# Will this change to a Trainium2 kernel pass its check?

The kernel runs 3 model parts in a row (bertl, olmo1, exaone) on the 8 cores of one Trainium2 chip. It is written with Tile and Bass and kept as a source tree under src/, which a build step joins into one file. The check builds it, runs it in the instruction-level simulator with the race detector on, and compares the outputs with a reference. The source before the change passes.

## The change

~~~diff
--- a/src/bertl/load.py
+++ b/src/bertl/load.py
@@ -10,15 +10,16 @@
     ins = inputs(cx)
     tokens = ins["x"].rearrange("(j p) d -> j p d", p=P)
     for j in range(SEGMENTS * TILES):
-        cx.stream.load(f"b_x.{j}", tokens[j])
+        cx.stream.load(f"b_x.{j}", tokens[j], short=False)
         if j == TILES - 1:
             for n in "qkv":
-                cx.stream.load(f"b_w{n}", rows(ins[f"w_{n}"], KD))
+                cx.stream.load(f"b_w{n}", rows(ins[f"w_{n}"], KD), short=False)
             columns(cx, "b_qvec16", VEC, {n: ins[n] for n in ("b_q", "b_k", "b_v")})
     columns(cx, "b_fvec16", VEC, {n: ins[n] for n in ("b_up", "g_a", "b_a")})
 def o_weights(cx):
     ins = inputs(cx)
-    cx.stream.load("b_wo", ins["w_o"].rearrange("(r p) n -> p r n", p=P))
+    blocks = ins["w_o"].rearrange("(r p) n -> r p n", p=P)
+    cx.stream.load("b_wo", *[((slice(None), r), blocks[r]) for r in range(CORES)])
     for n in ("g_a", "b_a", "g_m", "b_m"):
         cx.stream.load("b_" + n.replace("_", ""), ins[n].partition_broadcast(MINE))
 def ffn_weights(cx):
--- a/src/common/stream.py
+++ b/src/common/stream.py
@@ -22,7 +22,7 @@
             self.pace(section)
             for part in parts:
                 at, src = part if isinstance(part, tuple) else ((slice(None),), part)
-                self.cx.nc.sync.dma_start(out=t[at], in_=src, max_dma_last_dim=SHORT if self.paced and short else None).then_inc(sem, 16)
+                self.cx.nc.sync.dma_start(out=t[at], in_=src, max_dma_last_dim=SHORT if short else None).then_inc(sem, 16)
         return t
 def columns(cx, name, at, vecs):
     parts = []
--- a/src/olmo1/finish.py
+++ b/src/olmo1/finish.py
@@ -17,7 +17,7 @@
             nc.vector.tensor_tensor(y1_in(cx, j)[:OWN, at], bank[:], cx.t["o_rows"][:, j - 1, at], ALU.add)
         else:
             y1 = cx.arena.slot("o_sum")[:OWN, :]
-            (nc.vector.tensor_copy, nc.scalar.copy)[n % 2](y1, bank[:])
+            nc.scalar.copy(y1, bank[:])
             cx.ex.gather(cx.y1[:, :, at], y1, "R i n -> S R i n")
     if j:
         tile = y1_in(cx, j)
--- a/src/schedule.py
+++ b/src/schedule.py
@@ -47,8 +47,8 @@
     warm(cx, 7)
     consts.build(cx)
     b_load.first(cx)
+    b_load.o_weights(cx)
     o_load.qkv_weights(cx)
-    b_load.o_weights(cx)
     b_load.ffn_weights(cx)
     o_load.tables(cx)
     o_load.vectors(cx)
@@ -94,18 +94,17 @@
     f0, n0 = b_finish.run(cx, 0), o_entry.norm(cx, 0)
     cx.enter("d1")
     d1 = b_ffn.down(cx, 1, ("act", "act"))
-    for stage in (f0, d1, f0, n0, d1, d1, n0):
+    for stage in (f0, d1, f0, n0, d1, n0, d1):
         lead(stage, 1)
     cx.enter("qa")
     qkv0 = o_entry.qkv(cx, 0)
     lead(qkv0, 1)
     o_load.o_weights(cx)
     o_load.gate_weights(cx, 1)
-    lead(qkv0, 6)
+    drain(qkv0)
     f1, n1 = b_finish.run(cx, 1), o_entry.norm(cx, 1)
     lead(f1, 2)
     lead(n1, 1)
-    drain(qkv0)
     cx.enter("qb")
     a0 = o_attention.run(cx, (0,))
     lead(a0, 1)
@@ -181,7 +180,7 @@
     yield from wait(2)
     for stage in (e_oproj.norm, e_ffn.gate, e_ffn.down):
         yield from stage(cx)
-    yield from wait(3)
+    yield from wait(4)
     yield from e_ffn.finish(cx)
 def wait(pieces):
     for _ in range(pieces):
~~~

## Review

The change reorders loads in src/schedule.py, splits the b_wo load into parts, and makes SHORT independent of paced in src/common/stream.py. How do load, pace and the semaphore count treat a load of several parts?

~~~text
$ cat -n src/common/stream.py | sed -n '1,60p'
1	from concourse import mybir
2	from src.common.dims import P
3	RING = 12
4	SHORT = 512
5	def rows(ap, k):
6	    return ap.rearrange("(p k) n -> p k n", p=P, k=k)
7	class Stream:
8	    def __init__(self, cx):
9	        self.cx, self.turn, self.paced = cx, 0, None
10	        self.sems = [cx.tc.alloc_semaphore(f"load{i}") for i in range(RING)]
11	    def pace(self, section):
12	        if self.cx.last_pe is not None and self.paced is not self.cx.last_pe:
13	            self.paced = self.cx.last_pe
14	            info = mybir.DependencyInfo(mybir.DependencyClass.Sync, mybir.DependencyReason.DATA)
15	            ins = self.paced.ins if hasattr(self.paced, "then_inc") else self.paced
16	            self.cx.tc.add_manual_dep(section, ins.name, info, reason="pace")
17	    def load(self, name, *parts, short=True):
18	        t = self.cx.t[name] if name in self.cx.t else self.cx.new(name)
19	        sem = self.sems[self.turn % RING]
20	        self.turn += 1
21	        with self.cx.tc.tile_critical(name="load_" + name.replace(".", "_"), done={(sem, 16 * len(parts)): [t[:]]}) as section:
22	            self.pace(section)
23	            for part in parts:
24	                at, src = part if isinstance(part, tuple) else ((slice(None),), part)
25	                self.cx.nc.sync.dma_start(out=t[at], in_=src, max_dma_last_dim=SHORT if self.paced and short else None).then_inc(sem, 16)
26	        return t
27	def columns(cx, name, at, vecs):
28	    parts = []
29	    for n, vec in vecs.items():
30	        k = vec.shape[0] // P
31	        parts.append(((slice(None), slice(at[n], at[n] + k)), vec.rearrange("(p k) -> p k", p=P)))
32	    return cx.stream.load(name, *parts)
~~~

Each load takes the next of 12 semaphores, declares done at 16 times the number of parts, and issues its transfers on nc.sync; paced is None until a load finds a last_pe. Which loads and stages stand in what order in src/schedule.py?

~~~text
$ cat -n src/schedule.py | sed -n '1,75p'
1	from contextlib import ExitStack
2	from src.bertl import attention as b_attention
3	from src.bertl import ffn as b_ffn
4	from src.bertl import finish as b_finish
5	from src.bertl import load as b_load
6	from src.bertl import oproj as b_oproj
7	from src.bertl import plan as b_plan
8	from src.bertl import qkv as b_qkv
9	from src.common import act, consts, exchange, inbox
10	from src.common.context import Ctx
11	from src.common.dims import BF16, CORES, ENG
12	from src.common.matmul import warm
13	from src.common.order import drain, lead, some, weave
14	from src.exaone import attention as e_attention
15	from src.exaone import ffn as e_ffn
16	from src.exaone import keys as e_keys
17	from src.exaone import load as e_load
18	from src.exaone import oproj as e_oproj
19	from src.exaone import plan as e_plan
20	from src.exaone import qkv as e_qkv
21	from src.olmo1 import attention as o_attention
22	from src.olmo1 import entry as o_entry
23	from src.olmo1 import ffn as o_ffn
24	from src.olmo1 import finish as o_finish
25	from src.olmo1 import load as o_load
26	from src.olmo1 import norm as o_norm
27	from src.olmo1 import plan as o_plan
28	STAGES = ["start", "q0", "q1", "a1", "u0", "d0", "u1", "d1", "qa", "qb", "ab", "ga", "da", "gb0", "gb1", "gb2", "gb3", "db", "tail"]
29	RINGS = {"mm": [0, 1, 2], "up": [0, 1, 2, 5], "ln": [3, 4], "pv": [5], "sc": [3, 4], "tp": [6, 7], "l3": [5, 6, 7]}
30	IN_ORDER = {ENG.PE, ENG.Activation, ENG.DVE, ENG.Pool, ENG.SP}
31	def plan():
32	    return inbox.plan("start", "tail") + consts.plan("start", "tail") + b_plan.buffers() + o_plan.buffers() + e_plan.buffers()
33	def run(tc, ins, outs):
34	    with ExitStack() as stack:
35	        cx = Ctx(tc, ins, outs, stack, plan(), STAGES, RINGS)
36	        cx.y0 = [tc.nc.dram_tensor(f"y0_{s}", [CORES, 48, 1024], BF16) for s in range(2)]
37	        cx.y1 = tc.nc.dram_tensor("y1_0", [CORES, 16, 2048], BF16)
38	        drams = [d[:, :, :] for d in [*cx.y0, cx.y1]]
39	        stack.enter_context(exchange.opened(cx, inbox.SIZES, drams, 80))
40	        stack.enter_context(tc.manual_schedule(engines=IN_ORDER))
41	        first_layer(cx)
42	        second_layer(cx)
43	        both_last(cx)
44	def first_layer(cx):
45	    scalar, vector = cx.nc.scalar.copy, cx.nc.vector.tensor_copy
46	    act.want(cx, act.EXP)
47	    warm(cx, 7)
48	    consts.build(cx)
49	    b_load.first(cx)
50	    o_load.qkv_weights(cx)
51	    b_load.o_weights(cx)
52	    b_load.ffn_weights(cx)
53	    o_load.tables(cx)
54	    o_load.vectors(cx)
55	    cx.core = cx.nc.gpsimd.partition_id()
56	    b_load.residuals(cx, 0)
57	    b_load.residuals(cx, 1)
58	    consts.build_mine(cx)
59	    o_load.constants(cx)
60	    cx.enter("q0")
61	    qkv0 = b_qkv.run(cx, 0)
62	    lead(qkv0, 3)
63	    b_load.vectors(cx, "qvec", vector)
64	    drain(qkv0)
65	    cx.enter("q1")
66	    weave(b_attention.run(cx, 0), b_qkv.run(cx, 1))
67	    cx.enter("a1")
68	    drain(b_attention.run(cx, 1))
69	    b_load.vectors(cx, "fvec", scalar)
70	    drain(b_oproj.project(cx, 0))
71	    norm0, project1, norm1 = b_oproj.finish(cx, 0), b_oproj.project(cx, 1), b_oproj.finish(cx, 1)
72	    lead(norm0, 1)
73	    drain(o_load.turn_tables(cx))
74	    cx.enter("u0")
75	    drain(norm0, project1)
~~~

The listing ends at line 75 of the schedule; the diff moves the drain(qkv0) of the qa stage up, ahead of f1 and n1. Which stages are interleaved in lines 76 to 155 of src/schedule.py?

~~~text
$ cat -n src/schedule.py | sed -n '76,155p'
76	    lead(norm1, 1)
77	    fold = o_load.fold_qkv_weights(cx)
78	    scalar(cx.new("o_vec")[:], cx.t["o_vec16"][:])
79	    lead(fold, 2)
80	    up0 = b_ffn.up(cx, 0)
81	    lead(up0, 2)
82	    drain(norm1)
83	    lead(up0, 2)
84	    o_load.gate_weights(cx, 0)
85	    drain(up0)
86	    cx.enter("d0")
87	    weave(b_ffn.down(cx, 0, ("dve", "act")), some(fold, 3))
88	    cx.enter("u1")
89	    up1 = b_ffn.up(cx, 1)
90	    weave(some(up1, 3), fold)
91	    drain(b_oproj.residual(cx, 0), b_oproj.residual(cx, 1), up1)
92	    act.want(cx, act.EXP)
93	def second_layer(cx):
94	    f0, n0 = b_finish.run(cx, 0), o_entry.norm(cx, 0)
95	    cx.enter("d1")
96	    d1 = b_ffn.down(cx, 1, ("act", "act"))
97	    for stage in (f0, d1, f0, n0, d1, d1, n0):
98	        lead(stage, 1)
99	    cx.enter("qa")
100	    qkv0 = o_entry.qkv(cx, 0)
101	    lead(qkv0, 1)
102	    o_load.o_weights(cx)
103	    o_load.gate_weights(cx, 1)
104	    lead(qkv0, 6)
105	    f1, n1 = b_finish.run(cx, 1), o_entry.norm(cx, 1)
106	    lead(f1, 2)
107	    lead(n1, 1)
108	    drain(qkv0)
109	    cx.enter("qb")
110	    a0 = o_attention.run(cx, (0,))
111	    lead(a0, 1)
112	    drain(n1, a0)
113	    qkv1, norm0 = o_entry.qkv(cx, 1), o_norm.run(cx, 0)
114	    lead(qkv1, 4)
115	    o_load.gate_weights(cx, 2)
116	    o_load.gate_weights(cx, 3)
117	    lead(qkv1, 2)
118	    lead(norm0, 2)
119	    drain(qkv1, norm0)
120	    cx.enter("ab")
121	    o_load.down_weights(cx, 0)
122	    a123, g0 = o_attention.run(cx, (1, 2, 3)), o_ffn.gate(cx, 0, ["ab", "ga", "ga", "ga"])
123	    lead(a123, 7)
124	    for _ in range(3):
125	        lead(g0, 1)
126	        lead(a123, 1)
127	    lead(g0, 1)
128	    cx.enter("ga")
129	    o_load.down_weights(cx, 1)
130	    e_load.past(cx, "k")
131	    lead(g0, 8)
132	    n1 = o_norm.run(cx, 1)
133	    lead(n1, 3)
134	    drain(g0, n1)
135	    e_load.vectors(cx)
136	    e_load.tables(cx)
137	    e_load.constants(cx)
138	def both_last(cx):
139	    cx.enter("da")
140	    d0, keys = o_ffn.down(cx, 0), e_keys.turn(cx)
141	    lead(d0, 2)
142	    weave(keys, d0)
143	    cx.enter("gb0")
144	    e_load.qkv_weights(cx)
145	    weave(second_group(cx), third_layer(cx))
146	    o_finish.store(cx, 3)
147	def second_group(cx):
148	    slots = ["gb0", "gb1", "gb2", "gb3"]
149	    gate = o_ffn.gate(cx, 1, slots)
150	    for s in range(4):
151	        for _ in range(4):
152	            next(gate)
153	            yield
154	        loads = {0: [lambda: e_load.past(cx, "v")], 1: [lambda: e_load.o_weights(cx)], 2: [lambda: e_load.gate_weights(cx, "gate")]}
155	        cx.enter((slots + ["db"])[s + 1])
~~~

The schedule does not show what one piece of o_finish holds. In src/olmo1/finish.py, which engine reads the bank, who reads o_sum, and what does the changed copy at line 20 replace?

~~~text
$ cat -n src/olmo1/finish.py | sed -n '1,60p'
1	from src.common import home
2	from src.common.consts import fold_rhs
3	from src.common.dims import ALU, CORES, OWN, P
4	from src.common.matmul import accumulate
5	from src.olmo1.plan import part_in, y1_in
6	def rows(cx):
7	    out = cx.new("o_rows")
8	    for j in range(3):
9	        cx.nc.sync.dma_start(out=out[:, j, :], in_=cx.t["o_x16.1"][j * OWN : (j + 1) * OWN, :])
10	def run(cx, j):
11	    nc = cx.nc
12	    for n in range(4):
13	        at = slice(n * 512, (n + 1) * 512)
14	        bank = cx.bank("mm", [OWN, 512])
15	        accumulate(cx, bank[:], [(fold_rhs(cx), part_in(cx, j)[:, at])])
16	        if j:
17	            nc.vector.tensor_tensor(y1_in(cx, j)[:OWN, at], bank[:], cx.t["o_rows"][:, j - 1, at], ALU.add)
18	        else:
19	            y1 = cx.arena.slot("o_sum")[:OWN, :]
20	            (nc.vector.tensor_copy, nc.scalar.copy)[n % 2](y1, bank[:])
21	            cx.ex.gather(cx.y1[:, :, at], y1, "R i n -> S R i n")
22	    if j:
23	        tile = y1_in(cx, j)
24	        home.send(cx, lambda r: tile[r * OWN : (r + 1) * OWN, :], tile[:OWN, :], tile)
25	    yield
26	def store(cx, j):
27	    out = cx.outs[1][j * P : (j + 1) * P, :]
28	    if j == 0:
29	        cx.nc.sync.dma_start(out=out.rearrange("(r i) n -> r i n", r=CORES), in_=cx.y1[:, :, :])
30	    else:
31	        cx.nc.sync.dma_start(out=out, in_=y1_in(cx, j))
~~~

The diff shows only part of src/bertl/load.py. Which pattern does the load of b_wo have before the change, and who else loads here?

~~~text
$ cat -n src/bertl/load.py | sed -n '1,60p'
1	from concourse import bass
2	from src.bertl.config import KD, KF, MINE, SEGMENTS, TILES
3	from src.bertl.plan import VEC
4	from src.common.consts import BIAS
5	from src.common.dims import CORES, OWN, P
6	from src.common.stream import columns, rows
7	def inputs(cx):
8	    return {k[6:]: v for k, v in cx.ins.items() if k.startswith("bertl_")}
9	def first(cx):
10	    ins = inputs(cx)
11	    tokens = ins["x"].rearrange("(j p) d -> j p d", p=P)
12	    for j in range(SEGMENTS * TILES):
13	        cx.stream.load(f"b_x.{j}", tokens[j])
14	        if j == TILES - 1:
15	            for n in "qkv":
16	                cx.stream.load(f"b_w{n}", rows(ins[f"w_{n}"], KD))
17	            columns(cx, "b_qvec16", VEC, {n: ins[n] for n in ("b_q", "b_k", "b_v")})
18	    columns(cx, "b_fvec16", VEC, {n: ins[n] for n in ("b_up", "g_a", "b_a")})
19	def o_weights(cx):
20	    ins = inputs(cx)
21	    cx.stream.load("b_wo", ins["w_o"].rearrange("(r p) n -> p r n", p=P))
22	    for n in ("g_a", "b_a", "g_m", "b_m"):
23	        cx.stream.load("b_" + n.replace("_", ""), ins[n].partition_broadcast(MINE))
24	def ffn_weights(cx):
25	    cx.stream.load("b_wup", rows(inputs(cx)["w_up"], KD))
26	    cx.stream.load("b_wdown", rows(inputs(cx)["w_down"], KF))
27	def vectors(cx, n, copy):
28	    copy(cx.new(f"b_{n}")[:], cx.t[f"b_{n}16"][:])
29	def residuals(cx, s):
30	    ins = inputs(cx)
31	    by_core = ins["x"].rearrange("(j c i) d -> j c i d", c=CORES, i=OWN)
32	    own, x1, queue = cx.new(f"b_xown.{s}"), cx.new(f"b_x1.{s}"), cx.nc.gpsimd
33	    for tile, n in ((own, "b_o"), (x1, "b_down")):
34	        queue.memset(tile[:], 0.0)
35	        queue.dma_start(out=tile[BIAS : BIAS + 1, :], in_=ins[n].unsqueeze(0))
36	    for j in range(TILES):
37	        src = by_core[s * TILES + j, bass.ds(cx.core, 1), :, :].squeeze(0)
38	        queue.dma_start(out=own[OWN * j : OWN * (j + 1), :], in_=src)
~~~

The stream lines showed paced set from cx.last_pe but not where that is set. In src/common/matmul.py, does warm go through accumulate, so that the loads of the start stage are paced or not?

~~~text
$ cat -n src/common/matmul.py | sed -n '1,45p'
1	from src.common.dims import BF16, P
2	def accumulate(cx, out, pairs, first=True, last=True):
3	    end = len(pairs) - 1
4	    for i, (lhsT, rhs) in enumerate(pairs):
5	        cx.last_pe = ins = cx.nc.tensor.matmul(out, lhsT, rhs, start=first and i == 0, stop=last and i == end)
6	    return ins
7	def side_by_side(cx, role, rows, chunks):
8	    stride = 32 if rows <= 32 else 64
9	    outs = []
10	    while len(outs) < chunks:
11	        bank = cx.bank(role, [P, 512])
12	        outs += [bank[at : at + rows, :] for at in range(0, P, stride)]
13	    return outs[:chunks]
14	def accumulate_chunks(cx, outs, steps):
15	    for i, (lhsT, rhs) in enumerate(steps):
16	        for n, out in enumerate(outs):
17	            cx.last_pe = cx.nc.tensor.matmul(out, lhsT, rhs(n), start=i == 0, stop=i == len(steps) - 1)
18	def warm(cx, n):
19	    zero = cx.new("warm")
20	    cx.nc.vector.memset(zero[:], 0.0)
21	    bank = cx.bank("mm", [P, 512])
22	    for i in range(n):
23	        cx.nc.tensor.matmul(bank[:], zero[:, :P], zero[:], start=i == 0, stop=i == n - 1)
24	def flip(cx, src, blocks, tokens, evacuate, group=8):
25	    per = min(blocks, 1024 // tokens, group)
26	    view = src.rearrange("t (p k) -> t k p", k=blocks)
27	    for k0 in range(0, blocks, per):
28	        n = min(per, blocks - k0)
29	        bank = cx.bank("tp", [P, per, tokens], dtype=BF16)
30	        for i in range(n):
31	            cx.nc.tensor.transpose(bank[:, i, :], view[:, k0 + i, :], cx.t["ident"][:tokens, :tokens])
32	        evacuate(bank[:, :n, :], k0, n)
~~~

warm sets no last_pe, so start loads are unpaced. The change swaps the last d1 and n0 pieces at line 97 of the schedule. In src/olmo1/entry.py, which banks and tiles do norm and qkv take, and how many pieces do they have?

~~~text
$ cat -n src/olmo1/entry.py | sed -n '1,78p'
1	from src.common.dims import ALU, CORES, OWN, P
2	from src.common.matmul import accumulate, flip
3	from src.common.norms import Layer
4	from src.common.softmax import turn
5	from src.olmo1.config import E, EPS, GROUPS, HEADS, KHALF, SCALE, own, span
6	from src.olmo1.plan import ROWS, normed_in
7	def norm(cx, g):
8	    nc, x = cx.nc, cx.t[f"b_y0.{g}"]
9	    norm = Layer(cx, f"o_n1.{g}")
10	    for i in range(2):
11	        norm.feed(x[:, i * 512 : (i + 1) * 512])
12	    norm.close(EPS)
13	    n, nT = cx.new(f"o_n.{g}"), cx.new(f"o_nT.{g}")
14	    norm.norm(n[:], x[:])
15	    yield
16	    def out(bank, k0, c):
17	        nc.vector.tensor_copy(nT[:, k0 : k0 + c, :], bank[:, :, ROWS - own(g) :])
18	        cx.ex.gather(normed_in(cx, g, k0 // c), nT[:, k0 : k0 + c, :], "R p k t -> S p R k t")
19	    flip(cx, n, KHALF, ROWS, out, group=KHALF // 2)
20	    yield
21	def by_sender(ap):
22	    return ap.rearrange("p (j r i) -> p r j i", r=CORES, i=OWN)
23	def gathered(ap):
24	    return ap.rearrange("p (r j i) -> p r j i", r=CORES, i=OWN)
25	def qkv(cx, g):
26	    nc, t, at = cx.nc, cx.t, span(g)
27	    if g == 0:
28	        for n in ("o_qT", "o_kT", "o_v"):
29	            cx.new(n)
30	    width = at.stop - at.start
31	    late = []
32	    for h in range(HEADS):
33	        banks = [cx.bank("up", [P, width]) for _ in "qkv"]
34	        for half in range(2):
35	            every = normed_in(cx, g, half)
36	            for part, (n, scale) in enumerate((("o_qT", SCALE), ("o_kT", 1.0), ("o_v", 1.0))):
37	                cols = slice((part * HEADS + h) * E, (part * HEADS + h + 1) * E)
38	                pairs = [(t["o_wqkv"][:, half * KHALF // 2 + k, cols], every[:, :, k, :]) for k in range(KHALF // 2)]
39	                accumulate(cx, banks[part][:], pairs, first=half == 0, last=half == 1)
40	                if half:
41	                    raw = cx.arena.slot("o_raw")[:, :width]
42	                    nc.scalar.mul(by_sender(raw), gathered(banks[part]), scale)
43	                    late.append((n, raw, h))
44	                yield
45	                if len(late) > 1:
46	                    place(cx, g, *late.pop(0))
47	    place(cx, g, *late.pop(0))
48	    yield
49	def place(cx, g, n, raw, h):
50	    t, at = cx.t, span(g)
51	    if n == "o_v":
52	        tiles = slice(GROUPS[g][0], GROUPS[g][-1] + 1)
53	        turn(cx, raw, t[n][:, tiles, h * E : (h + 1) * E], len(GROUPS[g]), cx.nc.scalar.copy)
54	    else:
55	        rotate(cx, raw, t[n][:, h, at], at)
56	def rotate(cx, raw, dst, at):
57	    v, t = cx.nc.vector, cx.t
58	    width = at.stop - at.start
59	    turned, scaled = (cx.arena.slot(n)[:, :width] for n in ("o_turn", "o_scaled"))
60	    swapped = cx.bank("sc", [P, width])
61	    cx.nc.tensor.matmul(swapped[:], t["o_swap"][:], raw, start=True, stop=True)
62	    v.tensor_tensor(scaled, raw, t["o_cos"][:, at], ALU.mult)
63	    v.tensor_tensor(turned, swapped[:], t["o_sin"][:, at], ALU.mult)
64	    v.tensor_tensor(dst, scaled, turned, ALU.add)
~~~

In src/bertl/finish.py, what do the pieces of run hold, and which banks and exchange operations do they take?

~~~text
$ cat -n src/bertl/finish.py | sed -n '1,60p'
1	from src.bertl.config import EPS, HALF, MINE, TILES
2	from src.bertl.plan import part_in
3	from src.common.consts import fold_window
4	from src.common.dims import CORES, OWN
5	from src.common.matmul import accumulate_chunks, side_by_side
6	from src.common.norms import Layer
7	def run(cx, s):
8	    t = cx.t
9	    norm, banks = Layer(cx, f"b_n2.{s}"), side_by_side(cx, "ln", MINE, 2)
10	    halves = [slice(n * HALF, (n + 1) * HALF) for n in range(2)]
11	    steps = [(t["resid"][:], lambda n: t[f"b_x1.{s}"][:, halves[n]])]
12	    steps += [(fold_window(cx, j, MINE), lambda n, j=j: part_in(cx, s, j)[:, halves[n]]) for j in range(TILES)]
13	    accumulate_chunks(cx, banks, steps)
14	    for bank in banks:
15	        norm.feed(bank)
16	    yield
17	    norm.close(EPS)
18	    z, y0 = cx.new(f"b_z.{s}"), cx.new(f"b_y0.{s}")
19	    for at, bank in zip(halves, banks):
20	        norm.centre(z[:, at], bank, t["b_gm"][:, at])
21	    for at in halves:
22	        norm.scale(y0[:, at], z[:, at], t["b_bm"][:, at])
23	    yield
24	def output(cx, s):
25	    cx.ex.gather(cx.y0[s][:, :, :], cx.t[f"b_y0.{s}"][:], "R p n -> S R p n")
26	def store(cx, s):
27	    out = cx.outs[0].rearrange("(s j r i) n -> s j r i n", s=2, r=CORES, i=OWN)
28	    for j in range(TILES):
29	        cx.nc.sync.dma_start(out=out[s, j], in_=cx.y0[s][:, OWN * j : OWN * (j + 1), :])
~~~

In src/bertl/ffn.py, what do the pieces of down hold, and how does it send b_part?

~~~text
$ cat -n src/bertl/ffn.py | sed -n '1,60p'
1	from src.bertl.config import HALF, KD, KF, N, PARTS, TILES
2	from src.bertl.plan import VEC, part_in, x1_in
3	from src.common.act import GELU, activation, want
4	from src.common.dims import ACT, CORES, OWN, P
5	from src.common.matmul import accumulate
6	def up(cx, s):
7	    t, hid = cx.t, cx.new(f"b_hid.{s}")
8	    w = t["b_wup"].rearrange("p k (m f) -> p k f m", f=KF)
9	    banks = [cx.bank("up", [P, N]) for _ in range(KF)]
10	    per = KD // PARTS
11	    for part in range(PARTS):
12	        x1 = x1_in(cx, s, part)
13	        for f, bank in enumerate(banks):
14	            pairs = [(w[:, part * per + k, f, :], x1[:, :, k, :]) for k in range(per)]
15	            if part < PARTS - 1:
16	                accumulate(cx, bank[:], pairs, first=part == 0, last=False)
17	            else:
18	                gelu(cx, bank, pairs, t[f"in_s{s}"], hid, f)
19	                yield
20	        if part < PARTS - 1:
21	            yield
22	def gelu(cx, bank, pairs, inbox, hid, f):
23	    t = cx.t
24	    bias = t["b_fvec"][:, VEC["b_up"] + f : VEC["b_up"] + f + 1]
25	    by_owner = hid[:, f, :].rearrange("p (j r i) -> p r j i", r=CORES, i=OWN)
26	    turned = lambda b: b.rearrange("p (r j i) -> p r j i", r=CORES, i=OWN)
27	    want(cx, GELU)
28	    evacuate = lambda b: activation(cx, by_owner, turned(b), ACT.Gelu_apprx_tanh, bias=bias)
29	    cx.pipe.run("up", "act", bank, pairs, evacuate, [t["b_wup"], inbox], [hid, t["b_fvec"]], first=False)
30	def down(cx, s, engines):
31	    t = cx.t
32	    for j in range(TILES):
33	        for n in range(2):
34	            part = cx.arena.slot("b_part")
35	            at = slice(n * HALF, (n + 1) * HALF)
36	            pairs = [(t[f"b_hid.{s}"][:, f, j * P : (j + 1) * P], t["b_wdown"][:, f, at]) for f in range(KF)]
37	            used = [t[f"b_hid.{s}"], t["b_wdown"]]
38	            cx.pipe.copy("down", engines[n], cx.bank("mm", [P, HALF]), pairs, part[:], used, part)
39	            cx.ex.scatter(part_in(cx, s, j)[:, at], part[:], "R (S i) n -> S (R i) n")
40	        yield
~~~

bertl finish and ffn show that swapping at line 97 puts the gather of entry.py line 18 before the last scatter of ffn.py line 39. Which semaphore does each send take in src/common/exchange.py?

~~~text
$ cat -n src/common/exchange.py | sed -n '1,80p'
1	from contextlib import contextmanager
2	from src.common.dims import GROUP
3	class Exchange:
4	    def __init__(self, cc):
5	        self.cc, self.free = cc, list(cc.sems)
6	    def _send(self, out, in_, **how):
7	        sem = self.free.pop(0)
8	        inc = self.cc.remote_dma_broadcast_einops(out, in_, remote_sem=sem, **how)
9	        self.cc.wait_inc(sem, inc, acquire=[out])
10	    def gather(self, out, in_, pattern):
11	        self._send(out, in_, repeat=pattern)
12	    def scatter(self, out, in_, pattern):
13	        self._send(out, in_, rearrange=pattern)
14	@contextmanager
15	def opened(cx, inboxes, drams, sems):
16	    outs = [cx.new(n)[:] for n in inboxes] + drams
17	    with cx.tc.collective(replica_groups=GROUP, shared_outs=outs, sems=sems) as cc:
18	        cx.ex = Exchange(cc)
19	        yield
~~~

exchange.py takes a fresh semaphore per send. Where do part_in, x1_in and the other inbox views lie in src/bertl/plan.py?

~~~text
$ cat -n src/bertl/plan.py | sed -n '1,60p'
1	from src.bertl.config import D, KD, KF, MINE, N, PARTS, SEGMENTS, TILES
2	from src.common import norms
3	from src.common.arena import bf, f32, ring
4	from src.common.dims import CORES, P
5	VEC = {"b_q": 0, "b_k": 1, "b_v": 2, "b_up": 0, "g_a": KF, "b_a": KF + KD}
6	def buffers():
7	    out = [
8	        *[bf(f"b_x.{j}", (D,), "start", ("q0", "q1")[j // TILES]) for j in range(SEGMENTS * TILES)],
9	        *[bf(f"b_w{n}", (KD, P), "start", "q1") for n in "qkv"],
10	        bf("b_wo", (CORES, D), "start", "u0"),
11	        bf("b_wup", (KD, KF * P), "start", "u1"),
12	        bf("b_wdown", (KF, D), "start", "d1"),
13	        bf("b_qvec16", (3,), "start", "a1"),
14	        f32("b_qvec", (3,), "start", "a1"),
15	        bf("b_fvec16", (KF + 2 * KD,), "start", "a1"),
16	        f32("b_fvec", (KF + 2 * KD,), "start", "u1"),
17	        *[bf(f"b_{n}", (D,), "start", "u1", MINE) for n in ("ga", "ba")],
18	        *[bf(f"b_{n}", (D,), "start", "qb", MINE) for n in ("gm", "bm")],
19	        *[x for n in ("b_raw", "b_p") for x in ring(bf, n, 3, (N,), "q0", "a1")],
20	        *ring(f32, "b_col", 4, (3,), "q0", "a1"),
21	        *ring(bf, "b_pT", 2, (TILES, N), "q0", "a1"),
22	        *ring(bf, "b_part", 6, (D // 2,), "d0", "d1"),
23	    ]
24	    for s, (q, a, o, u, d, e) in enumerate((("q0", "q1", "a1", "u0", "d0", "d1"), ("q1", "a1", "u0", "u1", "d1", "qa"))):
25	        out += [
26	            bf(f"b_xown.{s}", (D,), "start", o),
27	            bf(f"b_x1.{s}", (D,), "start", e),
28	            bf(f"b_xT.{s}", (KD, N), q, q),
29	            *[bf(f"b_{n}.{s}", (N,), q, a) for n in ("qT", "kT")],
30	            bf(f"b_v.{s}", (TILES, P), q, a),
31	            bf(f"b_mix.{s}", (CORES, MINE), a, o),
32	            *norms.plan(f"b_n1.{s}", MINE, 2, o, o),
33	            bf(f"b_n.{s}", (D,), o, "u1", MINE),
34	            bf(f"b_x1T.{s}", (KD, MINE), o, u),
35	            bf(f"b_hid.{s}", (KF, N), u, d),
36	            *norms.plan(f"b_n2.{s}", MINE, 2, e, e),
37	            f32(f"b_z.{s}", (D,), e, e, MINE),
38	            bf(f"b_y0.{s}", (D,), e, "gb2", MINE),
39	        ]
40	    return out
41	def mix_in(cx, s):
42	    return cx.t["in_d"][:, s * CORES * MINE : (s + 1) * CORES * MINE].rearrange("p (r t) -> p r t", r=CORES)
43	def x1_in(cx, s, part):
44	    n = CORES * KD * MINE // PARTS
45	    return cx.t[f"in_s{s}"][:, part * n : (part + 1) * n].rearrange("p (r k t) -> p r k t", r=CORES, k=KD // PARTS)
46	def part_in(cx, s, j):
47	    at = (s * TILES + j) * D
48	    return cx.t["in_b"][:, at : at + D]
~~~

bertl plan line 46 puts part_in in in_b. Where do normed_in, part_in and y1_in lie in src/olmo1/plan.py, and in which stages do o_wo, o_sum and the o_raw slots live?

~~~text
$ cat -n src/olmo1/plan.py | sed -n '1,75p'
1	from src.common import norms
2	from src.common.arena import bf, f32, ring
3	from src.common.dims import CORES, OWN, P
4	from src.olmo1.config import D, GROUPS, HALF, HEADS, KD, KF, KHALF, QKV, SLICES, T, TILES, own
5	VEC = {"lo": 0, "hi": KHALF, "g_m": 2 * KHALF}
6	NVEC = 2 * KHALF + KD
7	ROWS = 3 * OWN
8	def buffers():
9	    out = [
10	        bf("o_wlo", (KHALF, QKV), "start", "u1"),
11	        bf("o_whi", (KHALF, QKV), "start", "u1"),
12	        bf("o_wqkv", (KHALF, QKV), "u0", "qb"),
13	        *ring(bf, "o_fold", 4, (QKV,), "u0", "u1"),
14	        bf("o_wo", (HEADS, D), "qa", "ab"),
15	        *ring(bf, "o_wdown", 2, (KF // 2, D), "ab", "db"),
16	        bf("o_vec16", (NVEC,), "start", "u0"),
17	        f32("o_vec", (NVEC,), "q0", "gb0"),
18	        *[bf(f"o_{n}16", (TILES, P), "start", "a1") for n in ("cos", "sin")],
19	        *[bf(f"o_{n}", (T,), "q1", "qb") for n in ("cos", "sin")],
20	        bf("o_swap", (P,), "start", "qb"),
21	        bf("o_mask", (P,), "start", "ab"),
22	        *ring(bf, "o_raw", 3, (3 * P,), "qa", "qb"),
23	        *[x for n in ("o_turn", "o_scaled") for x in ring(bf, n, 2, (3 * P,), "qa", "qb")],
24	        bf("o_qT", (HEADS, T), "qa", "ab"),
25	        bf("o_kT", (HEADS, T), "qa", "ab"),
26	        bf("o_v", (TILES, HEADS * P), "qa", "ab"),
27	        *[x for n in ("o_raw_p", "o_p") for x in ring(bf, n, 3, (T,), "qb", "ab")],
28	        *ring(f32, "o_col", 4, (3,), "qb", "ab"),
29	        *ring(bf, "o_pT", 3, (TILES, P), "qb", "ab"),
30	        *ring(bf, "o_mix", 2, (HEADS, P), "qb", "ab"),
31	        *ring(bf, "o_part", 8, (512,), "qb", "ab"),
32	        *ring(bf, "o_sum", 8, (512,), "da", "db"),
33	        bf("o_rows", (3, D), "gb3", "tail", OWN),
34	        *ring(bf, "o_act", 3, (3 * P,), "ab", "gb3"),
35	    ]
36	    for s in range(SLICES):
37	        out += [bf(f"o_w{n}.{s}", (KD, KF * P // SLICES), ("u0", "qa", "qb", "qb")[s], f"gb{s}") for n in "gu"]
38	    for g, (q, n, f, d) in enumerate((("d1", "qb", "ga", "da"), ("qa", "ab", "gb0", "db"))):
39	        out += [
40	            *norms.plan(f"o_n1.{g}", ROWS, 2, q, q),
41	            bf(f"o_n.{g}", (HALF,), q, q, ROWS),
42	            bf(f"o_nT.{g}", (KHALF, own(g)), q, q),
43	            *norms.plan(f"o_n2.{g}", own(g), 4, n, f),
44	            bf(f"o_m.{g}", (D,), n, f, own(g)),
45	            bf(f"o_x16.{g}", (D,), n, "gb3" if g else "da", own(g)),
46	            bf(f"o_hT.{g}", (KD, own(g)), n, f),
47	            bf(f"o_hid.{g}", (KF, len(GROUPS[g]) * P), f if g else "ab", d),
48	        ]
49	    return out
50	def normed_in(cx, g, half):
51	    n = CORES * KHALF * own(g) // 2
52	    tile = cx.t[("in_n", "in_s0")[g]]
53	    return tile[:, half * n : (half + 1) * n].rearrange("p (r k t) -> p r k t", r=CORES, k=KHALF // 2)
54	def hidden_tiles(cx, g):
55	    return [cx.t[n] for n in (("in_n",), ("in_s0", "in_s1"))[g]]
56	def hidden_in(cx, g, k):
57	    tiles = hidden_tiles(cx, g)
58	    per = KD // len(tiles)
59	    view = tiles[k // per].rearrange("p (r k t) -> p r k t", r=CORES, k=per)
60	    return view[:, :, k % per, :]
61	def y1_in(cx, j):
62	    return cx.t[("in_s0", "in_s1", "in_n")[j - 1]][:, :D]
63	def part_in(cx, j):
64	    return cx.t["in_b"][:, j * D : (j + 1) * D]
~~~

olmo1 plan line 52 puts normed_in(0) in in_n. The load ring and SHORT in the start stage remain open. Does the check confirm that the changed kernel passes?

## Verdict

1. Start loads: b_wo moves ahead of o_wlo and o_whi and has 8 parts; done is 16 * len(parts) (stream.py 21), and each block fills t[:, r], as the old pattern did. Its arena place runs from start to u0. A thirteenth load reused a ring semaphore before as well: open, likely harmless.
2. SHORT now also goes to the start loads other than b_x and b_wq, b_wk, b_wv. warm sets no last_pe, so they got no SHORT before: open, likely a mere split.
3. d1: the gather into in_n (olmo1 plan 52) now precedes the last scatter into in_b (bertl plan 46). The inboxes differ, each send has its own semaphore (exchange.py 7), and the banks are tp and mm, disjoint rings.
4. qa: qkv0 drains before f1. The ln and sc rings share banks 3 and 4; f1 finishes with its ln bank within two pieces, so no live bank is crossed. The group 1 senders still depend on n1 and hence f1.
5. o_finish: all four copies on ACT keep the same bank, o_sum slot and gather; Tile's ordinary dependencies likely order them.
6. The heaviest risk is the load ring, likely ordered by Tile: passes.

Forecast: passes.

## The check

~~~text
tile_stack_bertl_olmo1_exaone.py: 41 modules, 1576 lines
Relative error of output 0 in the simulator: 4.131e-03
Relative error of output 1 in the simulator: 7.411e-03
Relative error of output 2 in the simulator: 1.084e-02
1 passed
~~~

## What the pass rests on

The check confirmed the pass with 1 passed, which does not show why. The safety of b_wo likely rests on the count 16 * len(parts) at stream.py line 21. What does the Tile page say on values in done and on shared semaphores?

~~~text
$ cat -n docs/trainium-docs/programming-models/02-tile.md | sed -n '130,180p'
(library or docs, not printed)
~~~

The reader of b_wo is oproj.py line 11. Which engine reads it?

~~~text
$ cat -n src/bertl/oproj.py | sed -n '1,45p'
1	from src.bertl.config import EPS, HALF, KD, MINE, PARTS
2	from src.bertl.plan import VEC, mix_in, x1_in
3	from src.common.dims import ACT, ALU, CORES
4	from src.common.matmul import accumulate_chunks, flip, side_by_side
5	from src.common.norms import Layer
6	def project(cx, s):
7	    t, mix = cx.t, mix_in(cx, s)
8	    cx.live["b_ln", s] = norm, banks = Layer(cx, f"b_n1.{s}"), side_by_side(cx, "mm", MINE, 2)
9	    at = lambda n: slice(n * HALF, (n + 1) * HALF)
10	    steps = [(t["resid"][:], lambda n: t[f"b_xown.{s}"][:, at(n)])]
11	    steps += [(mix[:, r, :], lambda n, r=r: t["b_wo"][:, r, at(n)]) for r in range(CORES)]
12	    accumulate_chunks(cx, banks, steps)
13	    for bank in banks:
14	        norm.feed(bank)
15	    yield
16	def finish(cx, s):
17	    nc, t = cx.nc, cx.t
18	    norm, banks = cx.live.pop(("b_ln", s))
19	    norm.close(EPS)
20	    norm.shift()
21	    normed, x1T = cx.new(f"b_n.{s}"), cx.new(f"b_x1T.{s}")
22	    norm.norm(normed[:, :HALF], banks[0])
23	    norm.norm_act(normed[:, HALF:], banks[1])
24	    yield
25	    def out(bank, k0, n):
26	        for k in range(k0, k0 + n):
27	            gain, bias = (t["b_fvec"][:, VEC[c] + k : VEC[c] + k + 1] for c in ("g_a", "b_a"))
28	            if k % 2:
29	                nc.vector.tensor_scalar(x1T[:, k, :], bank[:, k - k0, :], gain, bias, ALU.mult, ALU.add)
30	            else:
31	                nc.scalar.activation(x1T[:, k, :], bank[:, k - k0, :], ACT.Identity, bias=bias, scale=gain)
32	        cx.ex.gather(x1_in(cx, s, k0 // n), x1T[:, k0 : k0 + n, :], "R p k t -> S p R k t")
33	    flip(cx, normed, KD, MINE, out, group=KD // PARTS)
34	    yield
35	def residual(cx, s):
36	    v, t, x1 = cx.nc.vector, cx.t, cx.t[f"b_x1.{s}"][:MINE, :]
37	    v.tensor_tensor(x1, t[f"b_n.{s}"][:], t["b_ga"][:], ALU.mult)
38	    v.tensor_tensor(x1, x1, t["b_ba"][:], ALU.add)
39	    yield
~~~

The Tile page, lines 147 to 174, says that values in done count from the entry of the section, that an increment on a listed semaphore, unless it comes from another core, is held until the section before it on that semaphore has its full count, and that the kernel has to see to it that the body adds exactly the largest value on every path and that no other code uses the semaphore; oproj.py line 11 reads b_wo in matmuls. Which docs lines define a semaphore race against a data race?

~~~text
$ grep -rnE 'SemaphoreRace|RaceCondition|[Ss]emaphore race|race detector' docs
(library or docs, not printed)
~~~

The class that a race here would carry stays uncertain. The load of b_wo now adds 16 for each of CORES blocks, and its done value decides when the matmuls at oproj.py line 11 may read. With the value cut to one block's 16 and the total still listed, does the check fail, and under which name?

The change made b_wo a load of CORES parts, each adding 16 to one semaphore, so the done value 16 * len(parts) at src/common/stream.py line 21 is what shows all blocks landed before the matmuls of oproj.py line 11 read t["b_wo"][:, r]. With the tile listed at 16 and the full count kept on an empty list, later sections still count right, but the first 16 increments can come from different transfers, so the read is no longer ordered behind all blocks. The race detector should refuse this, likely as a semaphore race.

~~~diff
--- a/src/common/stream.py
+++ b/src/common/stream.py
@@ -18,7 +18,7 @@
         t = self.cx.t[name] if name in self.cx.t else self.cx.new(name)
         sem = self.sems[self.turn % RING]
         self.turn += 1
-        with self.cx.tc.tile_critical(name="load_" + name.replace(".", "_"), done={(sem, 16 * len(parts)): [t[:]]}) as section:
+        with self.cx.tc.tile_critical(name="load_" + name.replace(".", "_"), done={(sem, 16 * len(parts)): [], (sem, 16 if name == "b_wo" else 16 * len(parts)): [t[:]]}) as section:
             self.pace(section)
             for part in parts:
                 at, src = part if isinstance(part, tuple) else ((slice(None),), part)
~~~

Likely a SemaphoreRace in the run: the wait for 16 on the semaphore of b_wo can be met by increments of different block transfers; failing that, a RaceCondition between a block transfer and a matmul.

~~~text
tile_stack_bertl_olmo1_exaone.py: 41 modules, 1576 lines
E   concourse.bass_interp.WorkerRaceCondition: Worker process crashed during simulation: 1 (exit code 1), 2 (exit code 1), 3 (exit code 1), 4 (exit code 1), 6 (exit code 1), 7 (exit code 1), 8 (exit code 1)
E   Worker 1 raised bass_rust.SemaphoreRace: PE (I-694) waits for semaphore $112 load11 >= 16, which can be met by SP (I-222) (incremented it to 16) and also by SP (I-229) (incremented it to 128): on hardware the wait may pass after either.
E   (The other workers' errors are in this exception's `raised`, and on stderr.)
1 failed
~~~

## Why

The change makes the load of b_wo in src/bertl/load.py eight transfers, each adding 16 to one load semaphore. Line 21 of src/common/stream.py lists the tile at 16 * len(parts), so the value grew with the split, from 16 to 128, and the check passed. With b_wo listed at 16 and the full count kept on an empty list, worker 1 raised SemaphoreRace: the PE wait for load11 >= 16 could be met by SP I-222, which brought it to 16, or by SP I-229, which brought it to 128. The runs do not isolate the moved loads, SHORT, the reordered d1 and qa pieces, the ACT copies or wait(4). In these runs, b_wo listed at 16 times its number of parts held with eight parts, and b_wo listed at 16 while eight parts incremented failed.

Read before the verdict: src/common/stream.py:1-60, src/schedule.py:1-75, src/schedule.py:76-155, src/olmo1/finish.py:1-60, src/bertl/load.py:1-60, src/common/matmul.py:1-45, src/olmo1/entry.py:1-78, src/bertl/finish.py:1-60, src/bertl/ffn.py:1-60, src/common/exchange.py:1-80, src/bertl/plan.py:1-60, src/olmo1/plan.py:1-75.
